# Will this change to a Trainium2 kernel pass its check?

The kernel runs 3 model parts in a row (dcn, ernie, nllbd) on the 8 cores of one Trainium2 chip. It is written with Tile and Bass and kept as a source tree under src/, which a build step joins into one file. The check builds it, runs it in the instruction-level simulator with the race detector on, and compares the outputs with a reference. The source before the change passes.

## The change

~~~diff
--- a/src/ernie/attention.py
+++ b/src/ernie/attention.py
@@ -16,17 +16,20 @@
         self.banks = scores, turned, mixed
         self.p, self.pt, self.mo = (k.new(f"{part.name}.{n}") for n in ("p", "pt", "mo"))
     def steps(self):
-        pending = None
-        for turn, s in enumerate(self.part.units):
-            now = (s, turn, self.exponents(s, turn, self.scores(s, turn)))
-            if pending:
-                self.mix(*pending)
-            pending = now
+        units = list(enumerate(self.part.units))
+        flight = []
+        for unit in units + [None, None]:
+            flight.append((*unit, self.exponents(*unit, self.scores(*unit))) if unit else None)
+            oldest, middle, _ = ([None, None] + flight)[-3:]
+            out = self.product(*oldest[:2]) if oldest else None
+            if middle:
+                self.flip(*middle)
+            if oldest:
+                self.keep(oldest[1], out)
             yield
-        self.mix(*pending)
         self.k.exchange.swap([(self.k[f"{self.part.name}.mp"][:], self.mo[:])])
         yield
-    def scores(self, s, turn):
+    def scores(self, turn, s):
         k, nc, tiles = self.k, self.k.nc, s // 2 + 1
         keys = k["ernie.kvall"][:, :, 0, :].rearrange("p j (t n) -> p t j n", n=c.KEYS)
         rows = k["ernie.q"][:, s].rearrange("p h n -> p (h n)")
@@ -41,24 +44,27 @@
                 nc.tensor.matmul(ps[:, n - 1], lhsT=k.ident[:], rhs=k["ernie.mask"][:, s % 2], start=False, stop=True)
             out.append(ps[:, :n].rearrange("p t j n -> p (t j n)"))
         return out
-    def exponents(self, s, turn, ps):
+    def exponents(self, turn, s, ps):
         p = self.p[:, turn % 3]
         out = [p[:, 4 * i : 4 * i + x.shape[1] // 128].rearrange("p t n -> p (t n)") for i, x in enumerate(ps)]
         softmax.exponents(self.k, ps, out, self.k["ernie.st"][:, s], self.k["ernie.tops"][:, s], c.SCALE)
         return out
-    def mix(self, s, turn, p):
-        k, nc, tiles = self.k, self.k.nc, s // 2 + 1
-        _, turned, mixed = self.banks
+    def flip(self, turn, s, p):
+        k, turned, tiles = self.k, self.banks[1], s // 2 + 1
         softmax.normalize(k, p, k["ernie.st"][:, s], k["ernie.tops"][:, s])
         pt = k.arena.bank(turned[turn % len(turned)], (128, c.KEY_TILES, 128), BF16, name="turn")
         for t in range(tiles):
-            nc.tensor.transpose(pt[:, t, :], self.p[:, turn % 3, t, :], k.ident[:])
-        flipped = self.pt[:, turn % 2, :tiles]
-        nc.scalar.copy(flipped, pt[:, :tiles])
+            k.nc.tensor.transpose(pt[:, t, :], self.p[:, turn % 3, t, :], k.ident[:])
+        k.nc.scalar.copy(self.pt[:, turn % 2, :tiles], pt[:, :tiles])
+    def product(self, turn, s):
+        k, mixed, tiles = self.k, self.banks[2], s // 2 + 1
         out = k.arena.bank(mixed[turn % len(mixed)], (128, 128), F32, name="mix")
         for t in range(tiles):
-            nc.tensor.matmul(out[:], lhsT=k["ernie.v"][:, t, :], rhs=flipped[:, t, :], start=t == 0, stop=t == tiles - 1)
+            w = self.pt[:, turn % 2, t, :]
+            k.nc.tensor.matmul(out[:], lhsT=k["ernie.v"][:, t, :], rhs=w, start=t == 0, stop=t == tiles - 1)
+        return out
+    def keep(self, s, out):
         at = s * c.ROWS - self.part.first
         mo = self.mo[:, :, at : at + c.ROWS]
-        nc.vector.tensor_copy(mo, out[:].rearrange("p (h n) -> p h n", n=c.ROWS))
+        self.k.nc.vector.tensor_copy(mo, out[:].rearrange("p (h n) -> p h n", n=c.ROWS))
 
--- a/src/nllbd/attention.py
+++ b/src/nllbd/attention.py
@@ -16,7 +16,7 @@
         if mask is not None:
             nc.tensor.matmul(s[:], lhsT=k.ident[: c.POS, : c.POS], rhs=mask, start=False, stop=True)
         softmax.exponents(k, [s[:]], [p[:, h, :n]], *_stats(k, step, h), c.SCALE)
-    fill("softmax")
+    fill(f"softmax {step}")
     for h in range(c.HEADS):
         softmax.normalize(k, [p[:, h, :n]], *_stats(k, step, h))
     mixed = k.arena.bank(banks[0], (128, c.POS), F32, name="mix")
--- a/src/nllbd/plan.py
+++ b/src/nllbd/plan.py
@@ -8,16 +8,16 @@
 OWN = ("b_q", "b_k", "b_cq", "b_ck", "b_up")
 BIAS_ROWS = ("b_v", "b_cv", "b_o", "b_co", "b_down")
 ROWS = 8 * len(NORMS) + 4 + 4
-SMALL = ("ck", "cv", "q", "k", "v", "o", "cq", "co")
-MEM, RUN = "nllbd.mem", "nllbd.run"
+SMALL = {"memory": ("ck", "cv"), "small": ("q", "k", "v", "o", "cq", "co")}
+MEM, RUN = "ernie.qkv", "nllbd.run"
 BUFFERS = [
-    ("nllbd.vec.rows", (ROWS, 128), BF16, "dcn.load", MEM),
+    ("nllbd.vec.rows", (ROWS, 128), BF16, "dcn.c1", MEM),
     ("nllbd.vec.cols", (128, ROWS), F32, "dcn.load", RUN),
     ("nllbd.rows", (1, len(BIAS_ROWS), 128), BF16, "dcn.load", RUN),
     ("nllbd.tq", (c.POS, 1), F32, "dcn.load", MEM),
     ("nllbd.tk", (c.POS, c.POS), F32, "dcn.load", MEM),
     ("nllbd.mask", (c.POS, c.POS), BF16, "dcn.load", RUN),
-    ("nllbd.mem.n", (128, c.MEM_TILES, 1024), BF16, "early.attn", MEM),
+    ("nllbd.mem.n", (128, c.MEM_TILES, 1024), BF16, "dcn.c1", MEM),
     ("nllbd.mem.t", (128, c.KT, c.MEM), BF16, MEM, MEM),
     ("nllbd.ck", (128, c.MEM), BF16, MEM, RUN),
     ("nllbd.cv", (128, c.MEM_TILES, c.OWN), BF16, MEM, RUN),
@@ -50,6 +50,8 @@
     w = lambda n: ins["nllbd_w_" + n].rearrange("(k p) n -> p k n", p=128)
     def whole(name, shape):
         return Load("nllbd." + name, shape, [(lambda t: t[:], w(name))])
-    small = [(lambda t, i=i: t[:, i], w(n)) for i, n in enumerate(SMALL)]
-    return [Load("nllbd.small", (8, 8, 128), small), whole("up", (8, c.HIDDEN)), whole("down", (32, 128))]
+    def several(load):
+        parts = [(lambda t, i=i: t[:, i], w(n)) for i, n in enumerate(SMALL[load])]
+        return Load("nllbd." + load, (len(parts), 8, 128), parts)
+    return [several("memory"), several("small"), whole("up", (8, c.HIDDEN)), whole("down", (32, 128))]
 
--- a/src/nllbd/proj.py
+++ b/src/nllbd/proj.py
@@ -6,7 +6,8 @@
 ACT = mybir.ActivationFunctionType
 ALU = mybir.AluOpType
 def small(k, name):
-    return k.stream.get("nllbd.small")[:, plan.SMALL.index(name)]
+    load = next(load for load, names in plan.SMALL.items() if name in names)
+    return k.stream.get("nllbd." + load)[:, plan.SMALL[load].index(name)]
 def heads(k, w, x, bias, out, bank):
     acc = Accumulators(k, [bank], x.shape[2], 1)
     project(k, acc, [0], [(w, 0, x, c.KT)])
--- a/src/schedule.py
+++ b/src/schedule.py
@@ -64,22 +64,21 @@
         early, late = ernie_config.EARLY, ernie_config.LATE
         qkv.own(k)
         qkv.peer(k)
+        k.nllbd_vec.turn(4)
+        nllbd_tables.mask(k)
+        steps(memory.run(k, [6, 7]))
+        k.stream.release("nllbd.memory")
         attention.values(k, 0)
-        memory.fetch(k, k.nc.sync)
-        nllbd_tables.fetch(k, k.nc.sync)
         rest = other_work(k, late)
         fill = lambda gap: steps(rest, FILL.get(gap, 0))
         front(k, early, fill)
-        k.nllbd_vec.turn(5)
-        nllbd_tables.mask(k)
-        steps(memory.run(k, [6, 7]))
         layer.run(k, [4, 5, 6, 7], fill)
         steps(rest)
-        done1 = k.done1
         store(k, 0, [(*k.done0, k.y0[:, :])], k.y0[:, :])
-        store(k, 1, [(*done1, k.y1[:, :]), (*k.done2, k.y1[:, :])], k.y1[:, :])
+        store(k, 1, [(*k.done1, k.y1[:, :]), (*k.done2, k.y1[:, :])], k.y1[:, :])
         k.exchange.finish()
-FILL = {"mo": 4, "x1": 2, "pp": 2, "over": 2, "m0": 5, "y0": 4, "norm c": 1, "m1": 4, "y1": 4, "norm m": 1, "hid": 5, "y2": 4}
+FILL = {"mo": 4, "x1": 2, "pp": 3, "over": 3}
+FILL |= {"m0": 3, "y0": 4, "norm c": 2, "softmax 1": 1, "m1": 5, "y1": 5, "norm m": 2, "hid": 6, "y2": 4}
 def steps(work, n=None):
     for _ in work if n is None else range(n):
         if n is not None:
@@ -94,7 +93,12 @@
     deep.first(k, 1, [4, 5])
     cross.layer(k, 1, [0, 1])
     k.stream.hold(k["dcn.x2o"])
-    k.stream.follow(ernie_plan.loads(k.ins, me) + nllbd_plan.loads(k.ins, me))
+    ernie, nllbd = ernie_plan.loads(k.ins, me), nllbd_plan.loads(k.ins, me)
+    k.stream.follow(ernie[:3])
+    memory.fetch(k, k.nc.sync)
+    k.stream.follow(nllbd[:1] + ernie[3:4])
+    nllbd_tables.fetch(k, k.nc.sync)
+    k.stream.follow(ernie[4:] + nllbd[1:])
     deep.second(k, 0, 2)
     cross.layer(k, 2, [0, 1])
     deep.second(k, 1, 3, lambda: norm.center(k, 6))
~~~

## Review

The change moves loads, buffers and the order of attention steps. In which order does src/schedule.py emit the loads, the projections and the fills before the change?

~~~text
$ cat -n src/schedule.py | sed -n '1,80p'
1	from contextlib import ExitStack
2	from concourse import mybir
3	from src.common import consts, norms
4	from src.common.arena import Arena
5	from src.common.exchange import Exchange
6	from src.common.kernel import Kernel
7	from src.common.spmd import Core
8	from src.common.stream import SLOT, Stream
9	from src.dcn import config as dcn_config
10	from src.dcn import cross, deep, load, norm
11	from src.dcn import out as dcn_out
12	from src.dcn import plan as dcn_plan
13	from src.ernie import attention, mlp, oproj, qkv
14	from src.ernie import config as ernie_config
15	from src.ernie import out as ernie_out
16	from src.ernie import plan as ernie_plan
17	from src.ernie import tables as ernie_tables
18	from src.nllbd import config as nllbd_config
19	from src.nllbd import inputs, layer, memory
20	from src.nllbd import plan as nllbd_plan
21	from src.nllbd import tables as nllbd_tables
22	BF16 = mybir.dt.bfloat16
23	ET = mybir.EngineType
24	STAGES = [
25	    *("dcn.load", "dcn.c0", "dcn.d1", "dcn.c1", "dcn.d2", "dcn.d3", "ernie.qkv"),
26	    *("early.attn", "early.mlp", "nllbd.mem", "nllbd.run", "late.attn", "late.mlp"),
27	]
28	BESIDE = {
29	    "late.attn": {"early.attn", "early.mlp", "nllbd.mem", "nllbd.run"},
30	    "late.mlp": {"early.mlp", "nllbd.mem", "nllbd.run"},
31	}
32	RING = 27
33	def buffers():
34	    ring = [("ring", (128, RING * SLOT // 2), BF16, STAGES[0], STAGES[-1])]
35	    fixed = [(n, s, d, STAGES[0], STAGES[-1]) for n, s, d in consts.BUFFERS]
36	    return ring + fixed + dcn_plan.BUFFERS + ernie_plan.BUFFERS + nllbd_plan.BUFFERS
37	def shards():
38	    return dcn_config.shards() | ernie_config.shards() | nllbd_config.shards()
39	def run(tc, ins, outs):
40	    nc = tc.nc
41	    k = Kernel(tc, ins, outs)
42	    with ExitStack() as stack:
43	        k.arena = Arena(tc, STAGES, buffers(), BESIDE)
44	        k.arena.open(stack)
45	        k.y0 = nc.dram_tensor("y0_rank0", [1024, 1024], BF16)
46	        k.y1 = nc.dram_tensor("y1_rank0", [768, 1024], BF16)
47	        landing = dcn_plan.SHARED + ernie_plan.SHARED + nllbd_plan.SHARED
48	        for name in landing:
49	            k.new(name)
50	        shared = [k[n][:] for n in landing] + [k.y0[:, :], k.y1[:, :]]
51	        me = Core(nc.sync)
52	        load.vectors(k, nc.scalar)
53	        load.fetch(k, load.tiles(k), me, nc.sync)
54	        k.stream = Stream(tc, k.arena.sbuf_pool, k.arena.where["ring"], RING, nc.sync)
55	        k.stream.follow(dcn_plan.loads(ins, me))
56	        ernie_tables.fetch(k, me, nc.sync)
57	        consts.build(k)
58	        k.exchange = stack.enter_context(Exchange(tc, sems=48, shared=shared))
59	        norms.load_tables(k)
60	        stages(k, me)
61	def stages(k, me):
62	    with k.tc.manual_schedule(engines={ET.PE, ET.Activation, ET.DVE, ET.Pool, ET.SP}):
63	        first_layer(k, me)
64	        early, late = ernie_config.EARLY, ernie_config.LATE
65	        qkv.own(k)
66	        qkv.peer(k)
67	        attention.values(k, 0)
68	        memory.fetch(k, k.nc.sync)
69	        nllbd_tables.fetch(k, k.nc.sync)
70	        rest = other_work(k, late)
71	        fill = lambda gap: steps(rest, FILL.get(gap, 0))
72	        front(k, early, fill)
73	        k.nllbd_vec.turn(5)
74	        nllbd_tables.mask(k)
75	        steps(memory.run(k, [6, 7]))
76	        layer.run(k, [4, 5, 6, 7], fill)
77	        steps(rest)
78	        done1 = k.done1
79	        store(k, 0, [(*k.done0, k.y0[:, :])], k.y0[:, :])
80	        store(k, 1, [(*done1, k.y1[:, :]), (*k.done2, k.y1[:, :])], k.y1[:, :])
~~~

src/schedule.py lines 67 to 76 showed memory.fetch and tables.fetch after qkv.peer, and memory.run after front. The rest of the order past line 80 is missing. What do other_work, front and first_layer do?

~~~text
$ cat -n src/schedule.py | sed -n '80,133p'
80	        store(k, 1, [(*done1, k.y1[:, :]), (*k.done2, k.y1[:, :])], k.y1[:, :])
81	        k.exchange.finish()
82	FILL = {"mo": 4, "x1": 2, "pp": 2, "over": 2, "m0": 5, "y0": 4, "norm c": 1, "m1": 4, "y1": 4, "norm m": 1, "hid": 5, "y2": 4}
83	def steps(work, n=None):
84	    for _ in work if n is None else range(n):
85	        if n is not None:
86	            next(work, None)
87	def first_layer(k, me):
88	    load.turn(k)
89	    k.tmp = k.new("dcn.tmp")
90	    k.dcn_vec.turn(6)
91	    k.dcn_vec.add("d3", "n", dcn_config.KT)
92	    cross.layer(k, 0, [0, 1])
93	    deep.first(k, 0, [2, 3])
94	    deep.first(k, 1, [4, 5])
95	    cross.layer(k, 1, [0, 1])
96	    k.stream.hold(k["dcn.x2o"])
97	    k.stream.follow(ernie_plan.loads(k.ins, me) + nllbd_plan.loads(k.ins, me))
98	    deep.second(k, 0, 2)
99	    cross.layer(k, 2, [0, 1])
100	    deep.second(k, 1, 3, lambda: norm.center(k, 6))
101	    norm.variance(k, 7)
102	    last = deep.Third(k, [0, 1, 4, 5])
103	    last.own()
104	    ernie_tables.build(k, 6)
105	    norm.finish(k)
106	    last.peer()
107	    norm.output(k, last.acc)
108	def other_work(k, part):
109	    yield from attention.Attention(k, part, [0, 1], [2], [3]).steps()
110	    yield from oproj.run(k, part, [0, 1])
111	    norms.load_tables(k)
112	    oproj.peer(k, part, 2)
113	    yield
114	    yield from mlp.up(k, part, [(2, 3), (0, 1)])
115	    yield from mlp.down(k, part, [[0, 1, 2, 3]] * 2)
116	    ernie_out.turn(k, part, [0, 1])
117	    k.done2 = ernie_out.send(k, part)
118	    k.stream.release(*("ernie." + n for n in ("o", "gate", "up", "down")))
119	    yield
120	def store(k, i, waits, gathered):
121	    k.exchange.on_rank0(waits, [ET.SP], lambda: k.nc.sync.dma_start(out=k.outs[i][:, :], in_=gathered))
122	def front(k, part, fill):
123	    steps(attention.Attention(k, part, [4, 5], [6], [7]).steps())
124	    fill("mo")
125	    steps(oproj.run(k, part, [4]))
126	    fill("x1")
127	    oproj.peer(k, part, 5)
128	    steps(mlp.up(k, part, [(6, 7), (4, 5)]))
129	    steps(mlp.down(k, part, [[6], [7]], lambda: fill("pp")))
130	    ernie_out.turn(k, part, [4])
131	    inputs.hand_over(k, k[part.name + ".out0"])
132	    k.done1 = ernie_out.send(k, part)
133	    steps(dcn_out.send(k, [6, 7]))
~~~

The schedule builds one Arena from stages and a BESIDE table. How does src/common/arena.py place the buffers whose stages the change alters, and what does it reject?

~~~text
$ cat -n src/common/arena.py | sed -n '1,42p'
1	from concourse import bass, mybir
2	LIMIT = 207 * 1024
3	BANKS = 8
4	BANK_BYTES = 2048
5	def _size(shape, dtype):
6	    n = mybir.dt.size(dtype)
7	    for d in shape[1:]:
8	        n *= d
9	    return -(-n // 64) * 64
10	class Arena:
11	    def __init__(self, tc, stages, buffers, beside):
12	        self.tc, self.where, self.specs, self.when = tc, {}, {}, {}
13	        place = {name: i for i, name in enumerate(stages)}
14	        for name, shape, dtype, first, last in buffers:
15	            assert name not in self.specs, name
16	            self.specs[name] = (shape, dtype)
17	            used = set(stages[place[first] : place[last] + 1])
18	            self.when[name] = used, used.union(*(beside.get(s, ()) for s in used))
19	        self._place()
20	    def _meet(self, a, b):
21	        (a, near_a), (b, near_b) = self.when[a], self.when[b]
22	        return bool(a & near_b or b & near_a)
23	    def _place(self):
24	        size = {n: _size(*spec) for n, spec in self.specs.items()}
25	        for name in sorted(size, key=lambda n: (-size[n], n)):
26	            at = 0
27	            for lo, hi in sorted((self.where[o], self.where[o] + size[o]) for o in self.where if self._meet(o, name)):
28	                if at + size[name] <= lo:
29	                    break
30	                at = max(at, hi)
31	            self.where[name] = at
32	        self.top = max(self.where[n] + size[n] for n in size)
33	        assert self.top <= LIMIT, f"SBUF plan needs {self.top} bytes per partition: {sorted((-s, n) for n, s in size.items())[:50]}"
34	    def open(self, stack):
35	        self.sbuf_pool = stack.enter_context(self.tc.tile_pool(name="arena", bufs=1))
36	        self.psum_pool = stack.enter_context(self.tc.tile_pool(name="banks", bufs=1, space=bass.MemoryType.PSUM))
37	    def sb(self, name):
38	        shape, dtype = self.specs[name]
39	        return self.sbuf_pool.tile(list(shape), dtype, name=name.replace(".", "_"), offset=self.where[name])
40	    def bank(self, index, shape, dtype=mybir.dt.float32, name="acc"):
41	        assert _size(shape, dtype) <= BANK_BYTES and index < BANKS, (index, shape)
42	        return self.psum_pool.tile(list(shape), dtype, name=name, offset=index * BANK_BYTES)
~~~

The schedule makes a Stream with a ring of 27 slots at lines 32 and 54. How does src/common/stream.py queue, place, get and release the loads whose order and size the change alters?

~~~text
$ cat -n src/common/stream.py | sed -n '1,61p'
1	import math
2	from concourse import mybir
3	from src.common.spmd import span
4	SLOT = 4 * 1024
5	def fetch(tc, engine, sem, moves, tiles):
6	    with tc.tile_critical(done={(sem, 16 * len(moves)): tiles}):
7	        for dst, src in moves:
8	            engine.dma_start(out=dst, in_=src).then_inc(sem, 16)
9	class Load:
10	    def __init__(self, name, shape, parts):
11	        self.name, self.shape, self.parts = name, shape, parts
12	        self.slots = -(-2 * math.prod(shape) // SLOT)
13	class Stream:
14	    def __init__(self, tc, pool, base, slots, engine):
15	        self.tc, self.pool, self.base, self.n, self.engine = tc, pool, base, slots, engine
16	        self.sems = [tc.alloc_semaphore(f"slot{i}") for i in range(slots)]
17	        self.loads, self.cursor = [], 0
18	        self.owner = [None] * slots
19	        self.tiles, self.at = {}, {}
20	    def take(self, load):
21	        at = self.cursor if self.cursor + load.slots <= self.n else 0
22	        if any(self.owner[at : at + load.slots]):
23	            return None
24	        self.owner[at : at + load.slots] = [load.name] * load.slots
25	        self.cursor = (at + load.slots) % self.n
26	        name, dtype = "w_" + load.name.replace(".", "_"), mybir.dt.bfloat16
27	        self.tiles[load.name] = self.pool.tile([128, *load.shape], dtype, name=name, offset=self.base + at * SLOT)
28	        self.at[load.name] = at
29	        return self.tiles[load.name]
30	    def issue(self, load, tile):
31	        moves = [(view(tile), src) for view, src in load.parts]
32	        fetch(self.tc, self.engine, self.sems[self.at[load.name]], moves, [tile])
33	    def follow(self, loads):
34	        self.loads += loads
35	        self.pump()
36	    def pump(self):
37	        while self.loads and (tile := self.take(self.loads[0])) is not None:
38	            self.issue(self.loads.pop(0), tile)
39	    def hold(self, tile):
40	        self.engine.keepalive_nop([self.engine.lower_ap(tile[:])])
41	    def get(self, name):
42	        assert name in self.tiles, f"{name} is not loaded: the ring is too small or out of order"
43	        return self.tiles[name]
44	    def both(self, name):
45	        return self.get(name + ".0"), self.get(name + ".1")
46	    def release(self, *names):
47	        for name in names:
48	            assert name in self.owner, name
49	            self.owner = [None if o == name else o for o in self.owner]
50	        self.pump()
51	def rows_own_first(core, w, half, cols):
52	    n = half // 128
53	    parts = []
54	    for i, start in enumerate(core.halves(half)):
55	        src = w[span(start, half), cols].rearrange("(k p) n -> p k n", p=128)
56	        parts.append((lambda t, i=i: t[:, i * n : (i + 1) * n, :], src))
57	    return parts
58	def halves(name, core, w, half, cols):
59	    for i, start in enumerate(core.halves(half)):
60	        src = w[span(start, half), cols].rearrange("(k p) n -> p k n", p=128)
61	        yield Load(f"{name}.{i}", (half // 128, cols.stop - cols.start), [(lambda t: t[:], src)])
~~~

The schedule cuts ernie_plan.loads into ranges up to 3, 3 to 4 and from 4 on. Which loads and buffers does src/ernie/plan.py list, in which order and with which stages?

~~~text
$ cat -n src/ernie/plan.py | sed -n '1,76p'
1	from concourse import mybir
2	from src.common.stream import Load, rows_own_first
3	from src.common.spmd import span
4	from src.ernie import config as c
5	F32, BF16 = mybir.dt.float32, mybir.dt.bfloat16
6	BOTH = (128, 2 * c.KT, c.TOK)
7	QKV, ATTN = "ernie.qkv", "late.attn"
8	BUFFERS = [
9	    ("ernie.vec.rows", (16, 128), BF16, "dcn.load", "dcn.d3"),
10	    ("ernie.vec.cols", (128, 16), F32, "dcn.load", "late.mlp"),
11	    ("ernie.tab.n", (c.TILE, 4, c.DIM // 2), BF16, "dcn.load", "dcn.d3"),
12	    ("ernie.tab.d", (c.TILE, 4, c.DIM), BF16, "dcn.load", "dcn.d3"),
13	    ("ernie.tab", (128, 2, c.TOK), BF16, "dcn.load", QKV),
14	    ("ernie.tabr", (128, 2, c.TOK), F32, QKV, QKV),
15	    ("ernie.turn", (128, 128), BF16, "dcn.load", QKV),
16	    ("ernie.tq", (128, 2), F32, "dcn.load", "dcn.d3"),
17	    ("ernie.tk", (128, 4, c.KEYS), F32, "dcn.load", "dcn.d3"),
18	    ("ernie.mask", (128, 2, 4, c.KEYS), BF16, "dcn.load", ATTN),
19	    ("ernie.sq", BOTH, BF16, QKV, QKV),
20	    ("ernie.r", (128, c.TOK), F32, QKV, QKV),
21	    ("ernie.gx", BOTH, BF16, QKV, QKV),
22	    ("ernie.kv", (128, 2, c.TOK), BF16, QKV, "early.attn"),
23	    ("ernie.qs", (128, 2, 2, c.TOK), BF16, QKV, QKV),
24	    ("ernie.rope", (128, 2, 2, 2, c.TOK), BF16, QKV, QKV),
25	    ("ernie.kvall", (128, 4, 2, c.TOK), BF16, "dcn.load", ATTN),
26	    ("ernie.vt", (128, c.KEY_TILES, 4, c.KEYS), BF16, QKV, QKV),
27	    ("ernie.v", (128, c.KEY_TILES, c.DIM), BF16, QKV, ATTN),
28	    ("ernie.q", (128, c.UNITS, c.HEADS, c.ROWS), BF16, QKV, ATTN),
29	    ("ernie.st", (128, c.UNITS, 2), F32, QKV, ATTN),
30	    ("ernie.tops", (128, c.UNITS, 2, 2), F32, QKV, ATTN),
31	]
32	SHARED = ["ernie.kvall"]
33	def part_buffers(part):
34	    n, tiles, name = part.n, part.units[0] // 2 + 1, part.name
35	    block = (128, c.KT, n)
36	    attn, rest = name + ".attn", name + ".mlp"
37	    own = [
38	        ("p", (128, 3, tiles, 128), BF16, attn, attn),
39	        ("pt", (128, 2, tiles, 128), BF16, attn, attn),
40	        ("mo", (128, c.HEADS, n), BF16, attn, rest),
41	        ("x1", block, F32, rest, rest),
42	        ("x1o", block, BF16, rest, rest),
43	        ("gx", (128, 2 * c.KT, 2, n), BF16, rest, rest),
44	        ("sq", (128, 2 * c.KT, 2, n), BF16, rest, rest),
45	        ("r", (128, 2 * n), F32, rest, rest),
46	        ("act", (128, 2, 3, part.group, 2 * n), BF16, rest, rest),
47	        ("hid", (128, c.MT, 2 * n), BF16, rest, rest),
48	        ("part", (128, 3, c.KT, n), BF16, rest, rest),
49	        ("yo", block, BF16, rest, rest),
50	        *((f"out{i}", (rows, c.HALF), BF16, rest, rest) for i, rows in enumerate(part.tiles)),
51	    ]
52	    three = (128, 3, c.KT, n)
53	    landing = [("mp", (128, c.HEADS, n), BF16), ("x1p", three, BF16), ("pp", three, BF16)]
54	    own += [(s, shape, d, "dcn.load", rest) for s, shape, d in landing]
55	    return [(f"{name}.{s}", *spec) for s, *spec in own]
56	BUFFERS += part_buffers(c.EARLY) + part_buffers(c.LATE)
57	SHARED += [f"{p.name}.{s}" for p in (c.EARLY, c.LATE) for s in ("mp", "x1p", "pp")]
58	def loads(ins, core):
59	    w = {n: ins[f"ernie_w_{n}"] for n in ("q", "k", "v", "o", "gate", "up", "down")}
60	    cut = c.HALF
61	    def cols(n, i, width=cut):
62	        return rows_own_first(core, w[n], c.HALF, slice(i * width, (i + 1) * width))
63	    both = [
64	        (lambda t, view=view, i=i: view(t[:, :, i * c.DIM : (i + 1) * c.DIM]), src)
65	        for i, n in enumerate(("k", "v"))
66	        for view, src in cols(n, 0, c.DIM)
67	    ]
68	    out = [Load("ernie.kv", (8, 2 * c.DIM), both)]
69	    out += [Load(f"ernie.q.{i}", (8, cut), cols("q", i)) for i in range(2)]
70	    out += [Load("ernie.o", (16, cut), rows_own_first(core, w["o"], 1024, slice(0, cut)))]
71	    out += [Load(f"ernie.{n}", (8, c.HIDDEN), cols(n, 0, c.HIDDEN)) for n in ("gate", "up")]
72	    parts = [
73	        (lambda t, h=h: t[:, :, h * cut : (h + 1) * cut], w["down"][:, span(at, cut)].rearrange("(k p) n -> p k n", p=128))
74	        for h, at in enumerate(core.halves(c.HALF))
75	    ]
76	    return out + [Load("ernie.down", (c.MT, 2 * cut), parts)]
~~~

The new stages of nllbd.vec.rows and nllbd.mem.n start at dcn.c1. Which buffers and stages does src/dcn/plan.py hold?

~~~text
$ cat -n src/dcn/plan.py | sed -n '1,45p'
1	from concourse import mybir
2	from src.common.stream import halves
3	from src.dcn import config as c
4	F32, BF16 = mybir.dt.float32, mybir.dt.bfloat16
5	BLOCK = (128, c.KT, c.ROWS)
6	BUFFERS = [
7	    ("dcn.n0", (c.LEAD, 2, c.HALF), BF16, "dcn.load", "dcn.load"),
8	    ("dcn.n1", (c.NEXT, 2, c.HALF), BF16, "dcn.load", "dcn.load"),
9	    ("dcn.n2", (c.NEXT, 2, c.HALF), BF16, "dcn.load", "dcn.load"),
10	    ("dcn.vec.rows", (36, 128), BF16, "dcn.load", "dcn.load"),
11	    ("dcn.vec.cols", (128, 36), F32, "dcn.load", "dcn.d3"),
12	    ("dcn.x0o", BLOCK, BF16, "dcn.load", "dcn.d2"),
13	    ("dcn.x0p", BLOCK, BF16, "dcn.load", "dcn.d2"),
14	    ("dcn.x1o", BLOCK, BF16, "dcn.c0", "dcn.d2"),
15	    ("dcn.x1p", BLOCK, BF16, "dcn.load", "dcn.c1"),
16	    ("dcn.x2o", BLOCK, BF16, "dcn.c1", "dcn.d2"),
17	    ("dcn.x2p", BLOCK, BF16, "dcn.load", "dcn.d2"),
18	    ("dcn.x3o", BLOCK, BF16, "dcn.d2", "dcn.d2"),
19	    ("dcn.h1o", (128, 2 * c.KT, c.ROWS), BF16, "dcn.d1", "dcn.d3"),
20	    ("dcn.h1p", (128, 2 * c.KT, c.ROWS), BF16, "dcn.load", "dcn.d2"),
21	    ("dcn.h2o", BLOCK, BF16, "dcn.d2", "ernie.qkv"),
22	    ("dcn.h2p", BLOCK, BF16, "dcn.load", "dcn.d3"),
23	    ("dcn.tmp", (128, 2, c.ROWS), BF16, "dcn.load", "dcn.d2"),
24	    ("dcn.cen", BLOCK, BF16, "dcn.d2", "dcn.d3"),
25	    ("dcn.sq", BLOCK, BF16, "dcn.d2", "dcn.d2"),
26	    ("dcn.stat.o", (128, 2, c.ROWS), F32, "dcn.d2", "ernie.qkv"),
27	    ("dcn.stat.p", (128, 2, c.ROWS), F32, "dcn.load", "dcn.d3"),
28	    ("dcn.work", BLOCK, F32, "dcn.d3", "dcn.d3"),
29	    ("dcn.t", BLOCK, BF16, "dcn.d3", "dcn.d3"),
30	    ("dcn.ab", (128, 2, c.ROWS), BF16, "dcn.d3", "dcn.d3"),
31	    ("dcn.small", (128, 3, c.ROWS), F32, "dcn.d3", "dcn.d3"),
32	    ("dcn.yo", BLOCK, BF16, "dcn.d3", "late.mlp"),
33	    ("dcn.yp", (128, c.KT, 2 * c.NEXT), BF16, "dcn.load", "ernie.qkv"),
34	    ("dcn.out0", (c.LEAD, c.HALF), BF16, "late.attn", "late.attn"),
35	    ("dcn.out1", (c.NEXT, c.HALF), BF16, "late.attn", "late.attn"),
36	    ("dcn.out2", (c.NEXT, c.HALF), BF16, "late.attn", "late.attn"),
37	]
38	SHARED = ["dcn.x1p", "dcn.x2p", "dcn.h1p", "dcn.h2p", "dcn.stat.p", "dcn.yp"]
39	def loads(ins, core):
40	    out = []
41	    for name in ("c0", "d1.0", "d1.1", "c1", "d2", "c2", "d3"):
42	        key, _, part = name.partition(".")
43	        cols = slice(int(part or 0) * c.HALF, (int(part or 0) + 1) * c.HALF)
44	        out += halves("dcn." + name, core, ins["dcn_w_" + key], c.HALF * (2 if key == "d2" else 1), cols)
45	    return out
~~~

Answers: arena lines 20 to 31 place by size and let only disjoint stages share bytes; stream lines 20 to 50 issue in list order and bind one semaphore to a first slot; in the diff the attention rotates p by 3 and pt by 2. Open hazards: ring order or blocking, shared bytes of the moved nllbd buffers, PSUM banks 6 and 7, exchange counts. How does src/common/exchange.py count and wait?

~~~text
$ cat -n src/common/exchange.py | sed -n '1,64p'
1	from concourse import mybir
2	from src.common.routes import ENGINES, NODE, Route, engines_in, share
3	CHIP = [list(range(8))]
4	POOL = [mybir.EngineType.Pool]
5	class Exchange:
6	    def __init__(self, tc, sems, shared):
7	        self.tc = tc
8	        self.guard = tc.collective(replica_groups=CHIP, sems=sems, shared_outs=shared)
9	    def __enter__(self):
10	        self.c = self.guard.__enter__()
11	        self.free, self.open = list(self.c.sems), []
12	        return self
13	    def __exit__(self, *args):
14	        return self.guard.__exit__(*args)
15	    def _send(self, slot, plan, done=None):
16	        for arm in self.tc.SwitchCoreId(POOL, n=NODE):
17	            moves = plan(arm.logical % 8)
18	            if not moves:
19	                continue
20	            routes = [Route(arm, to) for to, *_ in moves]
21	            scale = 2 if any(len(engines_in(r.mask)) < ENGINES for r in routes) and len({m[0] for m in moves}) == 1 else 1
22	            engines = share([r.mask for r in routes], [m[3] // scale for m in moves])
23	            transfers = [r.transfer(m[1], m[2], e, slot) for r, m, e in zip(routes, moves, engines)]
24	            self.c.remote_dma_fused(transfers, local_sem=done)
25	    def _full(self, plan, landing, late):
26	        slot, done = self.free.pop(0), self.free.pop(0)
27	        self._send(slot, plan, done)
28	        self.c.wait_inc(slot, ENGINES, acquire=landing, expected_ns=late)
29	        self.open.append(done)
30	    def swap(self, pairs, late=3000):
31	        each = ENGINES // len(pairs)
32	        plan = lambda rank: [(rank ^ 1, dst, src, each) for dst, src in pairs]
33	        self._full(plan, [d for d, _ in pairs], late)
34	    def die(self, landing, source, late=3000):
35	        slot = self.free.pop(0)
36	        plan = lambda rank: [(rank ^ q, landing[:, q - 1], source(q), 5) for q in (1, 2, 3)]
37	        self._send(slot, plan)
38	        self.c.wait_inc(slot, 15, acquire=[landing], expected_ns=late)
39	    def gather_half(self, dst, src, late=3000):
40	        plan = lambda rank: [(2 * p + rank % 2, dst(rank // 2), src, 4) for p in range(4)]
41	        self._full(plan, [dst(p) for p in range(4)], late)
42	    def finish(self):
43	        for done in self.open:
44	            self.c.wait_inc(done, ENGINES, block_collective=True)
45	    def scatter(self, plan, count, landing, late=3500):
46	        slot = self.free.pop(0)
47	        self._send(slot, plan)
48	        self.c.wait_inc(slot, count, acquire=landing, expected_ns=late)
49	    def to_rank0(self, pieces):
50	        slot, total = self.free.pop(0), 0
51	        for rank in range(8):
52	            total += sum(s for *_, s in pieces(rank)) // (1 if rank < 4 else 2)
53	        self._send(slot, lambda rank: [(0, dst, src, s) for dst, src, s in pieces(rank)])
54	        return slot, total
55	    def on_rank0(self, waits, engine_types, body):
56	        for arm in self.tc.SwitchCoreId(POOL + engine_types, n=NODE):
57	            if arm.logical % 8 == 0:
58	                for slot, total, buf in waits:
59	                    self.c.wait_inc(slot, total, acquire=[buf])
60	                body()
61	    def gather_all(self, dst, src, pattern="R p f -> S p R f", late=3500):
62	        slot = self.free.pop(0)
63	        inc = self.c.remote_dma_broadcast_einops(dst, src, remote_sem=slot, repeat=pattern)
64	        self.c.wait_inc(slot, inc, acquire=[dst], expected_ns=late)
~~~

The plan of ernie uses sizes from its config. Which units, hidden width, tiles and halves does src/ernie/config.py set, for ring slots and buffer sizes?

~~~text
$ cat -n src/ernie/config.py | sed -n '1,39p'
1	from dataclasses import dataclass
2	STRIDE = 4
3	TOK = 192
4	TILE = 96
5	HALF = 512
6	KT = HALF // 128
7	HEADS = 8
8	DIM = 128
9	ROWS = 16
10	UNITS = TOK // ROWS
11	KEYS = 32
12	KEY_TILES = TOK // KEYS
13	HIDDEN = 768
14	MT = HIDDEN // 128
15	SCALE = 0.088388348
16	EPS = 1e-6
17	NEG = -(2.0**30)
18	@dataclass(frozen=True)
19	class Part:
20	    name: str
21	    first: int
22	    n: int
23	    group: int
24	    tiles: tuple
25	    @property
26	    def span(self):
27	        return slice(self.first, self.first + self.n)
28	    @property
29	    def units(self):
30	        return list(reversed(range(self.first // ROWS, (self.first + self.n) // ROWS)))
31	EARLY = Part("early", 0, 48, 3, (48,))
32	LATE = Part("late", 48, 144, 1, (72, 72))
33	def shards():
34	    die = ("core_b", "hbm")
35	    out = {f"ernie_w_{n}": (None, "hbm") for n in ("q", "k", "v", "o")}
36	    out |= {f"ernie_w_{n}": (None, die) for n in ("gate", "up")}
37	    return out | {"ernie_w_down": (die, None)}
38	def rows_of(view, first, n, at):
39	    return view.rearrange("(n s) f -> n s f", s=STRIDE)[first : first + n, at, :].rearrange("n o f -> n (o f)")
~~~

The schedule now places memory.run after qkv.peer and in front of attention.values. Which tiles, banks, exchanges and ring releases does src/ernie/qkv.py have ahead of it?

~~~text
$ cat -n src/ernie/qkv.py | sed -n '1,58p'
1	from concourse import mybir
2	from src.common import norms
3	from src.common.matmul import Accumulators, project
4	from src.ernie import config as c
5	F32 = mybir.dt.float32
6	ALU = mybir.AluOpType
7	KV, STAT, Q, ROT = 4, 5, (6, 7, 0, 1), (2, 3)
8	def own(k):
9	    k.new("ernie.gx"), k.new("ernie.sq")
10	    _scaled(k, 0, k["dcn.yo"][:, :, 64:])
11	    k.kv_acc = Accumulators(k, [KV], c.TOK, 2)
12	    k.q_acc = [Accumulators(k, [b], c.TOK, 2) for b in Q]
13	    _project(k, 0)
14	def _scaled(k, half, x):
15	    gx, sq = (k[n][:, half * c.KT : (half + 1) * c.KT, :] for n in ("ernie.gx", "ernie.sq"))
16	    norms.gain_and_square(k, x, gx, sq, lambda i: k.ernie_vec.col("g_a", half * c.KT + i))
17	def _project(k, half, kv=True, q=range(4)):
18	    first = half * c.KT
19	    how = dict(first=half == 0, last=half == 1)
20	    gx = k["ernie.gx"][:, first : first + c.KT]
21	    if kv:
22	        project(k, k.kv_acc, range(2), [(k.stream.get("ernie.kv"), first, gx, c.KT)], **how)
23	    for g in q:
24	        w = k.stream.get(f"ernie.q.{g // 2}")
25	        project(k, k.q_acc[g], range(2), [(w, first, gx, c.KT)], column=g % 2 * 2, **how)
26	def peer(k):
27	    nc = k.nc
28	    _scaled(k, 1, k["dcn.yp"][:])
29	    _project(k, 1, q=())
30	    r, tab = k.new("ernie.r"), k.new("ernie.tabr")
31	    ps = norms.column_sums(k, STAT, [k["ernie.sq"][:]], c.TOK)
32	    norms.rstd(k, r[:], ps[:], c.EPS, scale=1.0 / (2 * c.HALF))
33	    nc.vector.tensor_tensor(tab[:], k["ernie.tab"][:], norms.over(r[:], 2), op=ALU.mult)
34	    kv, copies, tmp = k.new("ernie.kv"), k.new("ernie.qs"), k.new("ernie.rope")
35	    nc.vector.tensor_tensor(kv[:, 1, :], k.kv_acc(1), r[:], op=ALU.mult)
36	    rope(k, kv[:, 0:1, :], k.kv_acc.tiles[0][:, 0:1, :], copies[:, 1, 0:1], tmp[:, 1, :, 0:1], ROT[1])
37	    k.stream.release("ernie.kv")
38	    kvall = k["ernie.kvall"]
39	    k.exchange.gather_half(lambda pair: kvall[:, pair], kv[:])
40	    q = k.new("ernie.q")
41	    for g in range(4):
42	        _project(k, 1, kv=False, q=(g,))
43	        out = q[:, :, 2 * g : 2 * g + 2, :].rearrange("p s h n -> p h s n")
44	        rope(k, out, k.q_acc[g].tiles[0][:], copies[:, g % 2], tmp[:, g % 2], ROT[g % 2])
45	    k.stream.release("ernie.q.0", "ernie.q.1")
46	def rope(k, out, raw, copy, tmp, bank):
47	    nc, tab, n = k.nc, k["ernie.tabr"], raw.shape[1]
48	    cos, sin = (norms.over(tab[:, i, :], n) for i in range(2))
49	    nc.scalar.copy(copy, raw)
50	    rot = k.arena.bank(bank, (128, n, c.TOK), F32, name="rot")
51	    for i in range(n):
52	        nc.tensor.matmul(rot[:, i, :], lhsT=k["ernie.turn"][:], rhs=copy[:, i, :], start=i == 0, stop=i == n - 1)
53	    a, b = tmp[:, 0], tmp[:, 1]
54	    nc.vector.tensor_tensor(a, raw, cos, op=ALU.mult)
55	    nc.vector.tensor_tensor(b, rot[:], sin, op=ALU.mult)
56	    if len(out.shape) == 4:
57	        a, b = (x.rearrange("p h (s n) -> p h s n", n=c.ROWS) for x in (a, b))
58	    nc.vector.tensor_tensor(out, a, b, op=ALU.add)
~~~

Answers: in exchange lines 25 to 48 the done semaphores of _full are waited for only in finish (line 44), die and scatter pass no done; qkv lines 37 to 45 release kv before kvall is gathered. Reuse of sent sources is a hazard too. The sizes, sends and allocations of the nllbd part are needed. Which constants, exchanges, allocations and shard homes do its files state?

~~~text
$ grep -rnE '^[A-Z_, ]+ = [0-9A-Z(]|exchange\.|k\.new\(|hbm|fill|bank' src/nllbd
src/nllbd/proj.py:10:def heads(k, w, x, bias, out, bank):
src/nllbd/proj.py:11:    acc = Accumulators(k, [bank], x.shape[2], 1)
src/nllbd/proj.py:14:def rows(k, w, x, tiles, bias, out, bank):
src/nllbd/proj.py:17:    ps = k.arena.bank(bank, (n, tiles, c.OWN), F32, name="rows")
src/nllbd/proj.py:25:def output(k, step, w, x, bias, old, new, bank, fill):
src/nllbd/proj.py:27:    rows(k, w, x, 1, bias, y.rearrange("p (t n) -> p t n", t=1), bank)
src/nllbd/proj.py:28:    k.exchange.gather_all(landed[:], y)
src/nllbd/proj.py:29:    fill(f"y{step}")
src/nllbd/config.py:1:POS = 96
src/nllbd/config.py:2:PART = POS // 2
src/nllbd/config.py:3:KT = 8
src/nllbd/config.py:4:DIM = 64
src/nllbd/config.py:5:HEADS = 2
src/nllbd/config.py:6:OWN = HEADS * DIM
src/nllbd/config.py:7:MEM = 384
src/nllbd/config.py:8:MEM_TILES = MEM // 128
src/nllbd/config.py:9:HIDDEN = 512
src/nllbd/config.py:10:SCALE = 0.125
src/nllbd/config.py:11:EPS = 1e-5
src/nllbd/config.py:13:ALL = ("core_a", "core_b", "hbm")
src/nllbd/layer.py:3:def run(k, banks, fill):
src/nllbd/layer.py:5:    x0, x1, x2, out = k["nllbd.take"], k.new("nllbd.x1"), k.new("nllbd.x2"), k.new("nllbd.out")
src/nllbd/layer.py:6:    fill("over")
src/nllbd/layer.py:7:    inputs.norm(k, x0, "a", banks[2:4], fill)
src/nllbd/layer.py:8:    attention.own(k, banks, fill)
src/nllbd/layer.py:9:    fill("m0")
src/nllbd/layer.py:10:    proj.output(k, 0, proj.small(k, "o"), k["nllbd.m0"], "b_o", x0, x1, banks[0], fill)
src/nllbd/layer.py:11:    inputs.norm(k, x1, "c", banks[2:4], fill)
src/nllbd/layer.py:12:    attention.cross(k, banks, fill)
src/nllbd/layer.py:13:    fill("m1")
src/nllbd/layer.py:14:    proj.output(k, 1, proj.small(k, "co"), k["nllbd.m1"], "b_co", x1, x2, banks[0], fill)
src/nllbd/layer.py:16:    inputs.norm(k, x2, "m", banks[2:4], fill)
src/nllbd/layer.py:17:    hidden = mlp.up(k, banks[0])
src/nllbd/layer.py:18:    fill("hid")
src/nllbd/layer.py:19:    proj.output(k, 2, k.stream.get("nllbd.down"), hidden, "b_down", x2, out, banks[1], fill)
src/nllbd/inputs.py:6:HALVES = (slice(0, 512), slice(512, 1024))
src/nllbd/inputs.py:15:    k.exchange.scatter(plan, 8, [take[:]])
src/nllbd/inputs.py:16:def norm(k, x, which, banks, fill):
src/nllbd/inputs.py:18:    bn, mv, xn, h = (k.new("nllbd." + n) for n in ("bn", "mv", "xn", "h"))
src/nllbd/inputs.py:28:    fill("norm " + which)
(77 lines in all)
~~~

ernie.kv is sent to ranks of all four pairs. Which exchanges and tiles does src/ernie/oproj.py emit after the attention's mo swap?

~~~text
$ cat -n src/ernie/oproj.py | sed -n '1,33p'
1	from concourse import mybir
2	from src.common import norms
3	from src.common.matmul import Accumulators, project
4	from src.ernie import config as c
5	ALU = mybir.AluOpType
6	def run(k, part, banks):
7	    nc, name = k.nc, part.name
8	    w = k.stream.get("ernie.o")
9	    acc = Accumulators(k, banks, 512 // (c.KT // len(banks)), c.KT, used=part.n)
10	    for half, mixed in enumerate((k[name + ".mo"], k[name + ".mp"])):
11	        for m in range(c.KT):
12	            project(k, acc, [m], [(w, half * c.HEADS, mixed, c.HEADS)], first=half == 0, last=half == 1)
13	        yield
14	    x, xo = k.new(name + ".x1"), k.new(name + ".x1o")
15	    for m in range(c.KT):
16	        at = slice(64 + part.first, 64 + part.first + part.n)
17	        nc.vector.tensor_tensor(x[:, m, :], acc(m), k["dcn.yo"][:, m, at], op=ALU.add)
18	    nc.vector.tensor_copy(xo[:], x[:])
19	    k.exchange.die(k[name + ".x1p"][:], lambda q: xo[:])
20	    k.new(name + ".gx"), k.new(name + ".sq")
21	    _scaled(k, part, 0, xo[:])
22	    yield
23	def _scaled(k, part, q, x):
24	    half, pair = q % 2, q // 2
25	    gx, sq = (k[f"{part.name}.{n}"][:, half * c.KT : (half + 1) * c.KT, pair, :] for n in ("gx", "sq"))
26	    norms.gain_and_square(k, x, gx, sq, lambda i: k.ernie_vec.col("g_m", half * c.KT + i))
27	def peer(k, part, bank):
28	    name = part.name
29	    for q in (1, 2, 3):
30	        _scaled(k, part, q, k[name + ".x1p"][:, q - 1])
31	    r, sq = k.new(name + ".r"), k[name + ".sq"][:].rearrange("p b a n -> p b (a n)")
32	    ps = norms.column_sums(k, bank, [sq], 2 * part.n)
33	    norms.rstd(k, r[:], ps[:], c.EPS, scale=1.0 / (2 * c.HALF))
~~~

exchange.py lines 29 and 43 leave the done counts unread until finish. Placement by hand from arena lines 20 to 31 puts ernie.kv under late.x1, which a fill writes before m0's output. Which ranks send nllbd.take in src/nllbd/inputs.py, and does DVE read it before that fill?

~~~text
$ cat -n src/nllbd/inputs.py | sed -n '1,40p'
1	from concourse import mybir
2	from src.common import norms
3	from src.nllbd import config as c
4	ALU = mybir.AluOpType
5	ACT = mybir.ActivationFunctionType
6	HALVES = (slice(0, 512), slice(512, 1024))
7	def hand_over(k, source):
8	    take = k["nllbd.take"]
9	    def plan(rank):
10	        pair, half = divmod(rank, 2)
11	        if pair % 2 == 0:
12	            return []
13	        rows = slice(pair // 2 * c.PART, (pair // 2 + 1) * c.PART)
14	        return [(to, take[rows, HALVES[half]], source[:], 2) for to in range(8)]
15	    k.exchange.scatter(plan, 8, [take[:]])
16	def norm(k, x, which, banks, fill):
17	    nc, v = k.nc, k.nllbd_vec
18	    bn, mv, xn, h = (k.new("nllbd." + n) for n in ("bn", "mv", "xn", "h"))
19	    norms.load_tables(k)
20	    for i, cols in enumerate(HALVES):
21	        nc.vector.bn_stats(bn[:, i, :], x[:, cols])
22	    nc.vector.bn_aggr(mv[:, 0:2], bn[:])
23	    mean, r, shift = mv[:, 0:1], mv[:, 2:3], mv[:, 3:4]
24	    norms.rstd(k, r, mv[:, 1:2], c.EPS)
25	    nc.vector.tensor_scalar(shift, mean, r, -1.0, op0=ALU.mult, op1=ALU.mult)
26	    nc.vector.tensor_scalar(xn[:, HALVES[0]], x[:, HALVES[0]], mean, r, op0=ALU.subtract, op1=ALU.mult)
27	    nc.scalar.activation(xn[:, HALVES[1]], x[:, HALVES[1]], ACT.Identity, scale=r, bias=shift)
28	    fill("norm " + which)
29	    for half, bank in enumerate(banks):
30	        pt = k.arena.bank(bank, (128, 4, c.POS), mybir.dt.bfloat16, name="turn")
31	        for i in range(4):
32	            at = (4 * half + i) * 128
33	            nc.tensor.transpose(pt[:, i, :], xn[:, at : at + 128], k.ident[: c.POS, : c.POS])
34	        for i in range(4):
35	            b = 4 * half + i
36	            gain, bias = v.col("g_" + which, b), v.col("b_" + which, b)
37	            if i % 2:
38	                nc.scalar.activation(h[:, b, :], pt[:, i, :], ACT.Identity, scale=gain, bias=bias)
39	            else:
40	                nc.vector.tensor_scalar(h[:, b, :], pt[:, i, :], gain, bias, op0=ALU.mult, op1=ALU.add)
~~~

The last lines answered both: inputs.py lines 11 to 15 make ranks 2, 3, 6 and 7 send nllbd.take to every rank, and DVE reads it at line 21, ahead of the fill m0. This closes the risk on ernie.kv for its sends to ranks 2, 3, 6 and 7, as far as the placement by hand holds.

## Verdict

1. The change moves nllbd loads and the memory run forward, splits the small load, delays the attention product by one unit and changes fills.
2. Ring (stream.py 20-37): kv 16, q 17-20, nllbd.memory 21, o 22-25, gate 0-2, up 3-5, down 6-8 once d2 is freed, then small 9-11, nllbd.up 12-13, nllbd.down 14-15. Each load waits only for dcn loads released in the first layer, so no cycle shows.
3. SBUF (arena.py 20-31): by hand, mem.n lies at 6144-12288 above the ring, on n0 to n2, which are local tiles.
4. PSUM: memory.run 6, 7 follows, in traced order, the rope reads of these banks (qkv.py 35-44).
5. Attention: product(i-2) reads pt of the other parity than flip(i-1) writes; p rotates by 3; keep precedes the next product on bank 7.
6. The weightiest risk is ernie.kv, whose send has an unread done count. By hand late.x1 covers it, written in fill m0. DVE has by then read nllbd.take (inputs.py 11-21), sent by ranks of both dies after they used kvall. Library rules for this order were not read; it likely holds.

Forecast: passes.

## The check

~~~text
tile_stack_dcn_ernie_nllbd.py: 37 modules, 1399 lines
Relative error of output 0 in the simulator: 4.282e-03
Relative error of output 1 in the simulator: 5.258e-03
Relative error of output 2 in the simulator: 6.212e-03
1 passed
~~~

## What the pass rests on

The check passed, with relative errors up to 6.212e-03. The early load of nllbd.mem.n rests on its first stage dcn.c1 in src/nllbd/plan.py. How do the docs say a tile at a given offset waits for an older tile on its bytes that is still used later?

~~~text
$ grep -rnE 'offset=|overlap.*(tile|release)|tile slot|released (when|after|at)' docs/trainium-docs/programming-models/02-tile.md
(library or docs, not printed)
~~~

When does k.new in src/common/kernel.py make a tile, and does k[name] keep the older one?

~~~text
$ cat -n src/common/kernel.py | sed -n '1,10p'
1	class Kernel:
2	    def __init__(self, tc, ins, outs):
3	        self.tc, self.nc, self.ins, self.outs = tc, tc.nc, ins, outs
4	        self.arena = self.stream = self.exchange = self.consts = None
5	        self.live = {}
6	    def new(self, name):
7	        tile = self.live[name] = self.arena.sb(name)
8	        return tile
9	    def __getitem__(self, name):
10	        return self.live[name]
~~~

The byte choice matters if dcn.h1o is used again after memory.fetch is traced. Which uses of dcn.h1o and h1p does deep.second in src/dcn/deep.py make?

~~~text
$ cat -n src/dcn/deep.py | sed -n '1,41p'
1	from concourse import mybir
2	from src.common.matmul import Accumulators, project
3	from src.dcn import config as c
4	ACT = mybir.ActivationFunctionType
5	def _relu(k, acc, out, at, n, bias):
6	    for m in range(n):
7	        k.nc.scalar.activation(out[:, at + m, :], acc(m), ACT.Relu, bias=k.dcn_vec.col(bias, at + m))
8	def first(k, i, banks):
9	    out = k["dcn.h1o"] if i else k.new("dcn.h1o")
10	    w = k.stream.both(f"dcn.d1.{i}")
11	    acc = Accumulators(k, banks, c.ROWS, c.KT)
12	    project(k, acc, range(c.KT), [(w[0], 0, k["dcn.x0o"], c.KT), (w[1], 0, k["dcn.x0p"], c.KT)])
13	    _relu(k, acc, out, i * c.KT, c.KT, "d1")
14	    k.stream.release(f"dcn.d1.{i}.0", f"dcn.d1.{i}.1")
15	    at = slice(i * c.KT, (i + 1) * c.KT)
16	    k.exchange.swap([(k["dcn.h1p"][:, at], out[:, at])])
17	def second(k, i, bank, between=None):
18	    out = k["dcn.h2o"] if i else k.new("dcn.h2o")
19	    n = c.KT // 2
20	    w, peer = k.stream.both("dcn.d2"), k["dcn.h1p"]
21	    acc = Accumulators(k, [bank], c.ROWS, n)
22	    for m in range(n):
23	        parts = [(w[0], 0, k["dcn.h1o"], 8), (w[1], 0, peer, 4), (w[1], 4, peer[:, 4:], 4)]
24	        project(k, acc, [m], parts, column=i * n)
25	        if between and m == 0:
26	            between()
27	    _relu(k, acc, out, i * n, n, "d2")
28	    if i:
29	        k.stream.release("dcn.d2.0", "dcn.d2.1")
30	    at = slice(i * n, (i + 1) * n)
31	    k.exchange.swap([(k["dcn.h2p"][:, at], out[:, at])])
32	class Third:
33	    def __init__(self, k, banks):
34	        self.k, self.acc = k, Accumulators(k, banks, 512, c.KT, used=c.ROWS)
35	    def own(self):
36	        w = self.k.stream.get("dcn.d3.0")
37	        project(self.k, self.acc, range(c.KT), [(w, 0, self.k["dcn.h2o"], 4)], last=False)
38	    def peer(self):
39	        w, peer = self.k.stream.get("dcn.d3.1"), self.k["dcn.h2p"]
40	        project(self.k, self.acc, range(c.KT), [(w, 0, peer, 2), (w, 2, peer[:, 2:], 2)], first=False)
41	        self.k.stream.release("dcn.d3.0", "dcn.d3.1")
~~~

Answers: 02-tile.md line 48 says that where tiles placed with offset= overlap, the first write to a tile is held until every tile written before it on those bytes has been used for the last time; kernel.py line 7 makes a new tile each time; deep.py line 23 reads h1o after memory.fetch is traced, its projection runs before _relu. With the stage dcn.c1 taken away, does the new overlap with dcn.work make a cycle of waits?

The first stage dcn.c1 of nllbd.mem.n keeps its bytes from the dcn tiles that live while the early load waits for memory.run. With ernie.qkv as first stage, the placement puts h1o at 6144 to 10240 and dcn.work at 10240 to 14336 above the ring, while mem.n stays at 6144 to 12288. dcn.work is made after the fetch is traced, so its first write should wait for the last read of mem.n in memory.run. That read stands on PE behind qkv work that needs dcn.yo, made from dcn.work: a cycle, likely refused by the scheduler at the build.

~~~diff
--- a/src/nllbd/plan.py
+++ b/src/nllbd/plan.py
@@ -17,7 +17,7 @@
     ("nllbd.tq", (c.POS, 1), F32, "dcn.load", MEM),
     ("nllbd.tk", (c.POS, c.POS), F32, "dcn.load", MEM),
     ("nllbd.mask", (c.POS, c.POS), BF16, "dcn.load", RUN),
-    ("nllbd.mem.n", (128, c.MEM_TILES, 1024), BF16, "dcn.c1", MEM),
+    ("nllbd.mem.n", (128, c.MEM_TILES, 1024), BF16, MEM, MEM),
     ("nllbd.mem.t", (128, c.KT, c.MEM), BF16, MEM, MEM),
     ("nllbd.ck", (128, c.MEM), BF16, MEM, RUN),
     ("nllbd.cv", (128, c.MEM_TILES, c.OWN), BF16, MEM, RUN),
~~~

Likely a deadlock at the build: Tile's scheduler should report instructions waiting for a tile slot or release, with dcn_work (or another dcn tile on those bytes) waiting for the release of nllbd_mem_n. No simulator run should follow.

~~~text
tile_stack_dcn_ernie_nllbd.py: 37 modules, 1399 lines
E   concourse.bass_interp.DeadlockException: Deadlock detected!
E   Tile dcn_work_1644 (needed by I-1647, InstActivation from src/dcn/norm.py:38) is waiting for a slot of tag 'offset=120832 bytes=4096 bufs=1 align_bytes=32' of pool 'arena' (bufs=1); live tiles on the bytes of that tag's free slots: nllbd_mem_n_989.
E   If tiles on the same bytes must be live at the same time, give one of them other bytes, for example with offset= or a larger ring window.
Core 0 deadlocked waiting for tile slot dcn_work_1644 (space=SB, bytes=524288, tag=Some("offset=120832 bytes=4096 bufs=1 align_bytes=32_arena_95")) in I-1647
(cores stuck: [0]; every core's waits and its program are in check.log)
1 failed
~~~

## Why

In src/nllbd/plan.py the change gives nllbd.mem.n the stages dcn.c1 to ernie.qkv. memory.fetch now stands in first_layer, ahead of norm.finish, and memory.run reads the tile after qkv.peer. Since src/common/arena.py separates buffers whose stages meet, dcn.work, of stage dcn.d3, gets other bytes; that version passed. With only the first stage set to ernie.qkv, Tile's scheduler reported a deadlock at the build: dcn_work, at offset 120832, waited for a slot whose bytes the live nllbd_mem_n held. These runs do not isolate the ring order, the PSUM banks, the reordered attention or the bytes of ernie.kv. In the source before the change and in the version that passed, nllbd.mem.n shared no bytes with dcn tiles first written between its fetch and its last read; in the version that failed, it shared some with dcn.work.

Read before the verdict: src/schedule.py:1-80, src/schedule.py:80-133, src/common/arena.py:1-42, src/common/stream.py:1-61, src/ernie/plan.py:1-76, src/dcn/plan.py:1-45, src/common/exchange.py:1-64, src/ernie/config.py:1-39, src/ernie/qkv.py:1-58, src/ernie/oproj.py:1-33, src/nllbd/inputs.py:1-40.
